# Will this change to a Trainium2 kernel pass its check?

The kernel runs 3 model parts in a row (tinystar, lstm, stablelm) on the 8 cores of one Trainium2 chip. It is written with Tile and Bass and kept as a source tree under src/, which a build step joins into one file. The check builds it, runs it in the instruction-level simulator with the race detector on, and compares the outputs with a reference. The source before the change passes.

## The change

~~~diff
--- a/src/duet.py
+++ b/src/duet.py
@@ -3,7 +3,6 @@
 from src.common.types import Act
 from src.common.warm import warm
 from src.lstm import cell, project, start, steps
-from src.lstm.config import EARLY
 from src.stablelm import attend, heads, load, output
 class Duet:
     def __init__(self, lanes, arena, c, ls, sl, keys, stream, exchange, ins, vectors):
@@ -22,7 +21,6 @@
     def drive(self, i, quarters, step=(0, 1)):
         return lambda s: cell.drive(s, self.arena, self.c, self.ls, i, quarters, step)
     def second_drive(self, s):
-        s.pe.wait(s.dve, s.dve.n)
         self.drive(0, range(4), (1,))(s)
     def columns(self, s):
         load.columns(s, self.arena, self.c, self.sl, 4)
@@ -31,13 +29,8 @@
             warm(s, self.arena, 5, self.c.ident[:], self.ls.w_back[:, 0, :], n)
             s.done(s.pe, self.c.ident)
         return piece
-    def by_step(self, n):
-        return lambda s: s.give(("inputs", n // 2, n % 2), s.dve, cell.by_step(s, s.dve, self.ls, n // 2, n % 2))
-    def own_inputs(self, i):
-        def piece(s):
-            s.sp.wait(s.dve, s.dve.n)
-            project.own_columns(s, self.c, self.ls, i, self.own)
-        return piece
+    def own_inputs(self, s):
+        project.own_columns(s, self.c, self.ls, s.dve)
     def product(self, i):
         return lambda s: project.product(s, self.arena, self.c, self.ls, i, 7)
     def turned_rows(self, i):
@@ -58,8 +51,6 @@
         return lambda s: self.decode.scores(s, g)
     def rows(self, *groups):
         return lambda s: self.decode.rows(s, *groups)
-    def exp(self, s):
-        self.c.table(s, Act.Exp)
     def weigh(self, g):
         return lambda s: self.decode.weigh(s, g)
     def spread(self, g):
@@ -67,34 +58,31 @@
     def pieces(self):
         low, high = (0, 1), (2, 3)
         return (
-            (self.second_drive, self.by_step(2), self.by_step(3), self.own_inputs(0), self.late(3), self.drive(1, low), self.turn(2)),
-            (self.drive(1, high), self.by_step(4), self.by_step(5), self.own_inputs(1), self.columns, self.late(3), self.drive(2, low)),
-            (self.product(0), self.drive(2, (2,)), self.first_rows, self.by_step(6), self.late(3), self.drive(2, (3,)),
+            (self.second_drive, self.late(3), self.drive(1, low), self.turn(2)),
+            (self.drive(1, high), self.own_inputs, self.columns, self.late(3), self.drive(2, low)),
+            (self.product(0), self.drive(2, (2,)), self.first_rows, self.late(3), self.drive(2, (3,)),
              self.turned_rows(0), self.turn(2), self.warm(4)),
-            (self.statistics, self.late(3), self.own_inputs(2), self.drive(3, range(4), (0,))),
-            (self.by_step(7), self.own_inputs(3), self.late(1), self.own_columns, self.qkv(0), self.drive(3, range(4), (1,)),
-             self.turn(2)),
+            (self.statistics, self.late(3), self.drive(3, range(4), (0,))),
+            (self.late(1), self.own_columns, self.qkv(0), self.drive(3, range(4), (1,)), self.turn(2)),
             (self.turn(2), self.late(4), self.qkv(1), self.turn(1), self.rotate, self.turn(1), self.warm(4)),
             (self.product(1), self.queries, self.decode.prepare, self.late(2), self.turn(4), self.scores(0), self.turned_rows(1),
              self.scores(1), self.rows(0)),
-            (self.late(4), self.product(2), self.rows(1), self.exp, self.scores(2), self.weigh(0), self.weigh(1),
+            (self.late(4), self.product(2), self.rows(1), self.scores(2), self.weigh(0), self.weigh(1),
              self.turned_rows(2), self.scores(3), self.rows(2, 3), self.spread(0), self.spread(1)),
         )
     def sends(self):
         ls, sl, gather = self.ls, self.sl, self.exchange.gather
-        inputs = lambda n: lambda: start.send_inputs(ls, self.exchange, n)
         rows = lambda i: lambda: self.outputs.rows(self.exchange, ls, i)
         tokens, store = lambda: self.outputs.tokens(self.exchange, ls), self.outputs
-        return ((inputs(4), inputs(5)), (tokens, inputs(6)), (lambda: gather(sl.x[:], ls.first[:]), inputs(7), store.store_tokens), (), (rows(0),), (),
+        return ((), (tokens,), (lambda: gather(sl.x[:], ls.first[:]), store.store_tokens), (), (rows(0),), (),
                 (rows(1), lambda: store.store_rows(0)), (rows(2),))
     def run(self, outputs):
         self.outputs = outputs
         lanes, arena, c, ls, sl = self.lanes, self.arena, self.c, self.ls, self.sl
-        for n in range(EARLY):
-            start.send_inputs(ls, self.exchange, n, hold=n == 1)
+        start.send_inputs(ls, self.exchange)
         with Section(lanes, "start_state") as s:
             start.start_state(s, arena, c, ls)
-            c.table(s, Act.Sigmoid)
+            c.table(s, Act.Exp)
             load.small(s, self.ins, sl, self.vectors)
             s.sp.wait(s.act, s.act.n)
             self.stream.pump(s, 2)
--- a/src/lstm/cell.py
+++ b/src/lstm/cell.py
@@ -1,4 +1,3 @@
-from src.common import moves
 from src.common.types import P, Act, Alu
 from src.lstm.config import CELL, FORGET, FT, IN, KT, OUT, SEQS
 def gate(arena, i, t, q, n=1):
@@ -8,25 +7,19 @@
     both = p.w_in[:, 0:2, :]
     s.dve.mark(s.lanes.nc.vector.tensor_tensor(both, both, p.w_in[:, FT:KT, :], Alu.add))
     s.hand(s.dve, p.w_in)
-def by_step(s, lane, p, i, t):
-    src = p.xt[2 * i + t]
-    view = src[:].rearrange("p r (f b) -> p f b r", f=FT)
-    n = moves.copy(s, lane, p.xs[i][:, t].rearrange("p f (b r) -> p f b r", r=8), view)
-    s.done(lane, p.xs[i], src)
-    return n
 def drive(s, arena, c, p, i, quarters, steps=(0, 1)):
     nc = s.lanes.nc
-    s.claim(s.pe, *(("inputs", i, t) for t in steps), ("gates", i % 2))
+    s.claim(s.pe, ("gates", i % 2))
     opens = lambda q, t: i > 0 and (q == IN if len(steps) == 2 else t == 0 and q in (IN, OUT))
     for q in quarters:
         for t in steps:
             out = gate(arena, i, t, q)
             for k in range(FT):
-                nc.tensor.matmul(out, lhsT=p.w_in[:, k, q * P:(q + 1) * P], rhs=p.xs[i][:, t, k, :], start=opens(q, t) and k == 0, stop=False,
+                nc.tensor.matmul(out, lhsT=p.w_in[:, k, q * P:(q + 1) * P], rhs=p.inputs(2 * i + t, k), start=opens(q, t) and k == 0, stop=False,
                                  skip_group_check=True)
             last = nc.tensor.matmul(out, lhsT=p.b_in[:, q * P:(q + 1) * P], rhs=c.ones[:, 0:SEQS], start=False, stop=False, skip_group_check=True)
     s.pe.mark(last)
-    s.done(s.pe, p.w_in, p.b_in, p.xs[i], c.ones, arena.pairs[i % 2])
+    s.done(s.pe, p.w_in, p.b_in, *(p.xt[min(2 * i + t, 1)] for t in steps), c.ones, arena.pairs[i % 2])
 def back(s, arena, p, i, t, state):
     nc, counts = s.lanes.nc, []
     for q in range(4):
@@ -43,22 +36,26 @@
     old, new = p.cell[t], p.cell[1 - t]
     flat = p.gate[:].rearrange("p q b -> p (q b)")
     s.act.wait(s.pe, most)
-    sig = s.act.mark(nc.scalar.activation(flat[:, 0:CELL * SEQS], gate(arena, i, t, IN, 2), Act.Sigmoid))
+    half = s.act.mark(nc.scalar.activation(flat[:, 0:CELL * SEQS], gate(arena, i, t, IN, 2), Act.Tanh, scale=0.5))
     tan = s.act.mark(nc.scalar.activation(p.gate[:, CELL, :], gate(arena, i, t, CELL), Act.Tanh))
-    s.dve.wait(s.act, sig)
-    s.dve.mark(nc.vector.tensor_tensor(p.prod[:, 1, :], p.gate[:, FORGET, :], old[:], Alu.mult))
+    s.dve.wait(s.act, half)
+    s.dve.mark(nc.vector.scalar_tensor_tensor(p.prod[:, 1, :], p.gate[:, FORGET, :], 1.0, old[:], Alu.add, Alu.mult))
     s.dve.wait(s.act, tan)
-    s.dve.mark(nc.vector.tensor_tensor(p.prod[:, 0, :], p.gate[:, IN, :], p.gate[:, CELL, :], Alu.mult))
+    s.dve.mark(nc.vector.scalar_tensor_tensor(p.prod[:, 0, :], p.gate[:, IN, :], 1.0, p.gate[:, CELL, :], Alu.add, Alu.mult))
     s.dve.wait_self()
-    n = s.dve.mark(nc.vector.tensor_tensor(new[:], p.prod[:, 0, :], p.prod[:, 1, :], Alu.add))
+    n = s.dve.mark(nc.vector.tensor_tensor(p.prod[:, 1, :], p.prod[:, 0, :], p.prod[:, 1, :], Alu.add))
     s.act.wait(s.pe, ready)
-    out = s.act.mark(nc.scalar.activation(p.gate[:, OUT, :], gate(arena, i, t, OUT), Act.Sigmoid))
+    out = s.act.mark(nc.scalar.activation(p.gate[:, OUT, :], gate(arena, i, t, OUT), Act.Tanh, scale=0.5))
     s.give(("gates", i % 2), s.act, out)
     s.done(s.act, arena.pairs[i % 2])
     s.act.wait(s.dve, n)
-    n = s.act.mark(nc.scalar.activation(p.prod[:, 0, :], new[:], Act.Tanh))
+    n = s.act.mark(nc.scalar.activation(p.prod[:, 0, :], p.prod[:, 1, :], Act.Tanh, scale=0.5))
+    s.dve.wait(s.act, out)
+    s.dve.mark(nc.vector.tensor_scalar(p.gate[:, OUT, :], p.gate[:, OUT, :], 0.5, 0.5, Alu.mult, Alu.add))
+    s.dve.mark(nc.vector.tensor_scalar(new[:], p.prod[:, 1, :], 0.5, None, Alu.mult))
     s.dve.wait(s.act, n)
-    s.hand(s.act, p.gate, p.prod, new)
+    s.dve.wait_self()
+    s.hand(s.act, p.gate, p.prod)
     s.dve.mark(nc.vector.tensor_tensor(p.send[t][:], p.gate[:, OUT, :], p.prod[:, 0, :], Alu.mult))
     s.hand(s.dve, p.send[t])
     s.hand(s.dve, p.gate, p.prod, *p.cell, skip=1)
--- a/src/lstm/config.py
+++ b/src/lstm/config.py
@@ -3,5 +3,5 @@
 FT = 6
 FIRST_I, PER = 32, 12
 IN, FORGET, CELL, OUT = range(4)
-EARLY = 4
+AHEAD = (1, STEPS - 1)
 
--- a/src/lstm/plan.py
+++ b/src/lstm/plan.py
@@ -1,14 +1,18 @@
 from src.common.types import BF16, F32, P
-from src.lstm.config import FT, HID, KT, PER, SEQS, STEPS
+from src.lstm.config import AHEAD, FT, HID, KT, PER, SEQS, STEPS
 class Plan:
+    def inputs(self, n, k):
+        src = self.xt[0] if n == 0 else self.xt[1]
+        return src[:].rearrange("p r (n f b) -> p n f r b", f=FT, b=PER)[:, max(n - 1, 0), k]
     def __init__(self, arena):
         early = arena.region("act", skip=3072)
-        self.xt = [early.take(f"ls_xt{n}", [P, 8, FT * PER], BF16) for n in range(STEPS)]
+        self.xt = [early.take(f"ls_xt{i}", [P, 8, n * FT * PER], BF16) for i, n in enumerate(AHEAD)]
         act = arena.region("act", skip=12 * 1024)
         self.state = [act.take(f"ls_state{i}", [P, 2, KT, SEQS], BF16) for i in range(4)]
+        h0t = act.at
         self.h0t = act.take("ls_h0t", [P, KT, SEQS], BF16)
-        self.xs = [act.take(f"ls_xs{i}", [P, 2, FT, SEQS], BF16) for i in range(4)]
-        self.xown = act.take("ls_xown", [P, STEPS, SEQS], BF16)
+        self.xown = arena.place("ls_xown", [P, STEPS, SEQS], BF16, h0t)
+        act = arena.region("act", skip=36 * 1024)
         self.send = [act.take(f"ls_send{i}", [P, SEQS], BF16) for i in range(2)]
         self.cell = [act.take(f"ls_cell{i}", [P, SEQS], F32) for i in range(2)]
         self.gate = act.take("ls_gate", [P, 4, SEQS], F32)
--- a/src/lstm/project.py
+++ b/src/lstm/project.py
@@ -1,10 +1,13 @@
 import concourse.bass as bass
 from src.common import moves
 from src.common.types import P, Alu
-from src.lstm.config import FT, KT, SEQS
-def own_columns(s, c, p, i, lane):
-    src = p.xs[i][:, :, bass.ds(c.pid % FT, 1), :].rearrange("p t f b -> p t (f b)")
-    s.load(lane, p.xown[:, 2 * i:2 * i + 2, :], src, p.xown, p.xs[i])
+from src.lstm.config import AHEAD, FT, KT, PER, SEQS
+def own_columns(s, c, p, lane):
+    for i, n in enumerate(AHEAD):
+        src = p.xt[i][:].rearrange("p r (n f b) -> p n f r b", f=FT, b=PER)[:, :, bass.ds(c.pid % FT, 1)]
+        out = p.xown[:, i:i + n, :].rearrange("p n (f r b) -> p n f r b", f=1, r=8)
+        lane.mark((s.lanes.nc.scalar.copy if lane is s.act else s.lanes.nc.vector.tensor_copy)(out, src))
+    s.done(lane, p.xown, *p.xt)
 def product(s, arena, c, p, i, bank):
     nc = s.lanes.nc
     ps = arena.bank(bank)[:, 0:2 * SEQS]
@@ -12,8 +15,11 @@
     for k in range(KT):
         last = nc.tensor.matmul(ps, lhsT=p.w_own[:, k, :], rhs=p.state[i][:, :, k, :], start=k == 0, stop=k == KT - 1)
     s.dve.wait(s.pe, s.pe.mark(last))
-    n = s.dve.mark(nc.vector.scalar_tensor_tensor(p.yt[:].rearrange("p t b -> p (t b)"), ps, p.b_own[:, 0:1],
-                                                  p.xown[:, 2 * i:2 * i + 2, :].rearrange("p t b -> p (t b)"), Alu.add, Alu.add))
+    by_core = lambda t: t.rearrange("p (r b) -> p r b", r=8)
+    for t in range(2):
+        out, x = p.yt[:, t, :].rearrange("p (b r) -> p r b", r=8), by_core(p.xown[:, 2 * i + t, :])
+        last = nc.vector.scalar_tensor_tensor(out, by_core(ps[:, t * SEQS:(t + 1) * SEQS]), p.b_own[:, 0:1], x, Alu.add, Alu.add)
+    n = s.dve.mark(last)
     s.give(bank, s.dve)
     s.give("yt", s.dve, n)
     s.done(s.pe, p.w_own, p.state[i], arena.pairs[bank // 2])
--- a/src/lstm/start.py
+++ b/src/lstm/start.py
@@ -1,7 +1,7 @@
 from src.common import moves
 from src.common.types import P
 from src.lstm import cell
-from src.lstm.config import FIRST_I, KT, PER, SEQS
+from src.lstm.config import AHEAD, FIRST_I, KT, PER, SEQS
 def turned(s, arena, c, p, ready):
     out = p.xsend[:].rearrange("p s f b -> p f s b")
     for h, (lane, first, n) in enumerate(((s.act, 0, 4), (s.dve, 4, 2))):
@@ -14,18 +14,23 @@
         s.done(lane, arena.pairs[3])
     s.done(s.dve, p.y0)
     s.done(s.pe, p.y0, c.ident, arena.pairs[3])
-def send_inputs(p, exchange, n, hold=False):
-    exchange.gather(p.xt[n][:], p.xsend[:, n].rearrange("p f b -> p (f b)"), hold=hold)
+def send_inputs(p, exchange):
+    first = 0
+    for xt, n in zip(p.xt, AHEAD):
+        exchange.gather(xt[:], p.xsend[:, first:first + n].rearrange("p n f b -> p (n f b)"))
+        first += n
 def start_state(s, arena, c, p):
     nc = s.lanes.nc
     ps = arena.bank16(4)
     n = moves.turn(s, c, ps, [p.h0[k // 4][:, k % 4 * P:(k % 4 + 1) * P] for k in range(KT)], slice(0, SEQS))
-    moves.copy_after(s, s.dve, p.h0t[:].rearrange("p k b -> p (k b)"), ps[:, 0:KT * SEQS], (s.pe, n))
+    by_core = lambda t: t.rearrange("p k (r b) -> p k r b", r=8)
+    natural = lambda t: t.rearrange("p (k b r) -> p k r b", r=8, b=PER)
+    moves.copy_after(s, s.dve, by_core(p.h0t[:]), natural(ps[:, 0:KT * SEQS]), (s.pe, n))
     s.hand(s.dve, p.h0t)
     ps = arena.bank16(5)
     nc.tensor.transpose(ps[:, 0:SEQS], p.c0[:], c.ident[0:SEQS, 0:SEQS])
     n = s.pe.mark(nc.tensor.transpose(ps[:, SEQS:SEQS + 1], p.b_row[:], c.ident[0:1, 0:1]))
-    moves.copy_after(s, s.act, p.cell[0][:], ps[:, 0:SEQS], (s.pe, n))
+    moves.copy_after(s, s.act, by_core(p.cell[0][:].unsqueeze(1)), natural(ps[:, 0:SEQS]), (s.pe, n))
     moves.copy(s, s.act, p.b_own[:], ps[:, SEQS:SEQS + 1])
     cell.fold(s, p)
     s.done(s.pe, *p.h0, p.c0, p.b_row, c.ident, arena.pairs[2])
--- a/src/lstm/steps.py
+++ b/src/lstm/steps.py
@@ -7,8 +7,6 @@
         if n == 0:
             state = p.h0t
             cell.back(s, arena, p, 0, 0, state)
-            ready, _ = (cell.by_step(s, s.dve, p, 0, k) for k in range(2))
-            s.pe.wait(s.dve, ready)
             cell.drive(s, arena, c, p, 0, (0, 1, 2), (0,))
             first = most = s.pe.n
             cell.drive(s, arena, c, p, 0, (3,), (0,))
--- a/src/schedule.py
+++ b/src/schedule.py
@@ -15,7 +15,7 @@
 from src.tinystar import layers as tinystar
 from src.tinystar import load as tinystar_load
 from src.tinystar.plan import Plan as TinystarPlan
-SENDS = 2 + 2 * 2 + STEPS + STEPS + 1 + 1 + STEPS // 2 + 2 + 2
+SENDS = 2 + 2 * 2 + 2 + STEPS + 1 + 1 + STEPS // 2 + 2 + 2
 DMAS = RING + 4
 def all_loads(ins, c, ts, ls, sl):
     first, second = tinystar_load.loads(ins, ts, 0), tinystar_load.loads(ins, ts, 1)
--- a/src/stablelm/plan.py
+++ b/src/stablelm/plan.py
@@ -28,11 +28,13 @@
         self.mv = early.take("sl_mv", [P, 2], F32)
         self.rstd = early.take("sl_rstd", [P, 1], F32)
         self.stat = early.take("sl_stat", [P, 8, GROUPS], F32)
-        early = arena.region("act", skip=3 * KB)
+        self.ht = arena.region("act", skip=26112).take("sl_ht", [P, KT, P], BF16)
+        early = arena.region("act", skip=26112 + 4 * KB)
         self.qkv = early.take("sl_qkv", [P, 3 * OWN], F32)
         self.rot = early.take("sl_rot", [P, 2, 8 * 2 * ROT], F32)
         self.qd = early.take("sl_qd", [P, OWN], BF16)
         self.qx = early.take("sl_qx", [P, 2, HEADS, BATCH], BF16)
+        assert early.at <= arena.region("act", skip=36 * KB).at
         late = arena.region("act", skip=8 * KB)
         self.y2all = [late.take(f"sl_y2all{i}", [P, 8, OWN], BF16) for i in range(2)]
         self.xn = arena.region("act", skip=43904).take("sl_xn", [P, HALF], BF16)
@@ -43,13 +45,12 @@
         self.px = [dead.take(f"sl_px{g}", [P, 2, 8, PER], BF16) for g in range(GROUPS)]
         self.conv = dead.take("sl_conv", [P, 2, P], F32)
         assert dead.at <= arena.region("const", skip=11 * KB).at
-        self.ht = arena.region("act", skip=26112).take("sl_ht", [P, KT, P], BF16)
         late = arena.region("act", skip=16 * KB)
         self.m1 = late.take("sl_m1", [P, HEADS, P], BF16)
         self.mix32 = late.take("sl_mix32", [P, OWN], F32)
         self.mixb = late.take("sl_mixb", [P, OWN], BF16)
         self.mixt = [late.take(f"sl_mixt{i}", [P, 2, P // 2], BF16) for i in range(2)]
         self.y2 = [late.take(f"sl_y2{i}", [P, OWN], BF16) for i in range(2)]
-        late = arena.region("act", skip=30 * KB)
+        late = arena.region("act", skip=3 * KB)
         self.mixall = [late.take(f"sl_mixall{i}", [P, 8, 2, P // 2], BF16) for i in range(2)]
 
~~~

## Review

The diff moves ls_xown, sl_qkv and sl_mixall inside the act region, so bytes may now be shared by live tiles. From the region and place calls in the plan hunks: where does each plan in src/ place tiles, and at which offsets of which region?

~~~text
$ grep -rnE 'region\(|\.place\(|skip=|def take|KB =' src
src/tinystar/start.py:30:    gap = arena.region("act", skip=36 * 1024).take("gap", [P, 2 * P], F32)
src/tinystar/plan.py:6:        act = arena.region("act")
src/tinystar/plan.py:11:        act = arena.region("act", skip=12 * 1024)
src/tinystar/plan.py:28:        self.htx = [arena.place(f"ts_htx{l}", [P, KT, P], BF16, at) for l, at in enumerate(wkv)]
src/tinystar/plan.py:29:        self.part, self.partx = (arena.place(f"ts_{name}", [P, D], BF16, pt + at) for name, at in (("part", 0), ("partx", 2048)))
src/tinystar/plan.py:34:        self.tokens = arena.region("act", skip=37 * 1024).take("ts_tokens", [P, D], BF16)
src/tinystar/plan.py:35:        const = arena.region("const", skip=2048)
src/tinystar/plan.py:37:        late = arena.region("act", skip=43904)
src/tinystar/plan.py:45:        ring = arena.region("ring")
src/common/arena.py:2:KB = 1024
src/common/arena.py:15:    def take(self, name, shape, dtype):
src/common/arena.py:22:        return self.arena.place(name, shape, dtype, at)
src/common/arena.py:31:    def region(self, name, skip=0):
src/common/stream.py:23:    def take(self):
src/common/order.py:45:    def hand(self, lane, *tensors, skip=0):
src/common/consts.py:7:        region = arena.region("const")
src/lstm/cell.py:64:    s.hand(s.dve, p.gate, p.prod, *p.cell, skip=1)
src/lstm/plan.py:5:        early = arena.region("act", skip=3072)
src/lstm/plan.py:7:        act = arena.region("act", skip=12 * 1024)
src/lstm/plan.py:19:        self.y0 = arena.region("act", skip=46080).take("y0", [P, FT * P], BF16)
src/lstm/plan.py:20:        const = arena.region("const", skip=11 * 1024)
src/lstm/plan.py:24:        raw = arena.region("raw")
src/lstm/plan.py:27:        self.h0 = [arena.region("ring", skip=(8 + 9 * i) * 1024).take(f"ls_h0{i}", [SEQS, HID // 2], BF16) for i in range(2)]
src/lstm/plan.py:28:        late = arena.region("ring", skip=62 * 1024)
src/stablelm/plan.py:3:KB = 1024
src/stablelm/plan.py:7:        const = arena.region("const", skip=14 * KB + 512)
src/stablelm/plan.py:16:        self.w = [arena.region("ring", skip=skip * KB).take(f"sl_w{n}", [P, KT, OWN], BF16) for n, skip in (("q", 0), ("k", 9), ("v", 54))]
src/stablelm/plan.py:17:        self.w_o = arena.region("ring", skip=9 * KB).take("sl_w_o", [P, KT, OWN], BF16)
src/stablelm/plan.py:18:        keys = arena.region("keys")
src/stablelm/plan.py:20:        keys = arena.region("keys", skip=P)
src/stablelm/plan.py:23:        self.values = [arena.region(name, skip=skip).take(f"sl_v{i}", [P, CHUNK, RUN], BF16) for i, (name, skip) in enumerate(places)]
src/stablelm/plan.py:24:        early = arena.region("act")
src/stablelm/plan.py:31:        early = arena.region("act", skip=3 * KB)
src/stablelm/plan.py:36:        late = arena.region("act", skip=8 * KB)
src/stablelm/plan.py:38:        self.xn = arena.region("act", skip=43904).take("sl_xn", [P, HALF], BF16)
src/stablelm/plan.py:39:        dead = arena.region("const", skip=2 * KB)
src/stablelm/plan.py:45:        assert dead.at <= arena.region("const", skip=11 * KB).at
src/stablelm/plan.py:46:        self.ht = arena.region("act", skip=26112).take("sl_ht", [P, KT, P], BF16)
src/stablelm/plan.py:47:        late = arena.region("act", skip=16 * KB)
src/stablelm/plan.py:53:        late = arena.region("act", skip=30 * KB)
(41 lines in all)
~~~

The grep listed the plans and their act offsets, but not the names behind each take nor how two names on the same bytes are ordered; the rule that orders hand, done and give stands in src/common/order.py, whose line 45 is in that list. How do hand, done, give, claim and mark order accesses to tiles?

~~~text
$ cat -n src/common/order.py | sed -n '1,80p'
1	class Lane:
2	    def __init__(self, engine, sem):
3	        self.engine, self.sem, self.n, self.seen = engine, sem, 0, {}
4	    def mark(self, inst, by=1):
5	        inst.then_inc(self.sem, by)
6	        self.n += by
7	        return self.n
8	    def wait(self, other, n):
9	        if n > self.seen.get(other, 0):
10	            self.engine.wait_ge(other.sem, n)
11	            self.seen[other] = n
12	    def wait_self(self):
13	        self.wait(self, self.n)
14	class Lanes:
15	    def __init__(self, tc, dmas):
16	        nc = tc.nc
17	        self.tc, self.nc = tc, nc
18	        self.spare = [tc.alloc_semaphore(f"dma{i}") for i in range(dmas)]
19	        self.pe = Lane(nc.tensor, tc.alloc_semaphore("lane_pe"))
20	        self.act = Lane(nc.scalar, tc.alloc_semaphore("lane_act"))
21	        self.dve = Lane(nc.vector, tc.alloc_semaphore("lane_dve"))
22	        self.pool = Lane(nc.gpsimd, tc.alloc_semaphore("lane_pool"))
23	        self.sp = Lane(nc.sync, None)
24	        self.dmas = []
25	    def dma(self):
26	        lane = Lane(None, self.spare.pop(0))
27	        self.dmas.append(lane)
28	        return lane
29	class Section:
30	    def __init__(self, lanes, name):
31	        self.lanes, self.name, self.keys, self.credits, self.arrivals = lanes, name, {}, {}, {}
32	        self.ends, self.hands, self.banks = {}, [], {}
33	        self.pe, self.act, self.dve, self.pool, self.sp = lanes.pe, lanes.act, lanes.dve, lanes.pool, lanes.sp
34	    def _all(self):
35	        return [self.pe, self.act, self.dve, self.pool, self.sp, *self.lanes.dmas]
36	    def __enter__(self):
37	        for lane in self._all():
38	            lane.n, lane.seen = 0, {}
39	        self.guard = self.lanes.tc.tile_critical(name=self.name, done=self.keys)
40	        self.guard.__enter__()
41	        return self
42	    def done(self, lane, *tensors):
43	        self.banks.update({(lane, t.name): (lane.n, t) for t in tensors if t.name.startswith("banks")})
44	        self.ends.setdefault(lane, {}).update((t.name, t) for t in tensors if not t.name.startswith("banks"))
45	    def hand(self, lane, *tensors, skip=0):
46	        self.hands.append((lane, lane.n + skip, tensors))
47	    def early(self, lane, *tensors):
48	        lane.engine.clobber_nop([lane.engine.lower_ap(t[:]) for t in tensors])
49	    def give(self, what, lane, n=None):
50	        self.credits.setdefault(what, []).append((lane, lane.n if n is None else n))
51	    def claim(self, lane, *what):
52	        for one in what:
53	            for other, n in self.credits.pop(one, ()):
54	                lane.wait(other, n)
55	    def arrived(self, lane, tensor):
56	        for dma, n in self.arrivals.get(tensor.name, ()):
57	            lane.wait(dma, n)
58	    def load(self, lane, out, in_, *tensors, engine=None, run=None):
59	        cap = {"max_dma_last_dim": run} if run else {}
60	        n = lane.mark((engine or self.lanes.nc.sync).dma_start(out=out, in_=in_, **cap), 16)
61	        if tensors:
62	            self.done(lane, *tensors)
63	        return n
64	    def __exit__(self, *args):
65	        if args[0] is None:
66	            for (lane, _), (n, bank) in self.banks.items():
67	                self.keys.setdefault((lane.sem, n), []).append(bank[:])
68	            for lane, n, tensors in self.hands:
69	                self.keys.setdefault((lane.sem, min(n, lane.n)), []).extend(t[:] for t in tensors)
70	            for lane in self._all():
71	                if lane.n:
72	                    self.keys.setdefault((lane.sem, lane.n), []).extend(t[:] for t in self.ends.get(lane, {}).values())
73	        return self.guard.__exit__(*args)
~~~

order.py lines 8-73 showed that hand records the lane count of that moment (plus skip), done records the section's last count (for banks tiles the count of that moment), and both become release points; lane.wait skips a count already seen. The state chain in cell.py now has new DVE reads of ls_gate and ls_prod and a deferred ls_cell write: which semaphore waits order each of those accesses?

~~~text
$ cat -n src/lstm/cell.py | sed -n '1,66p'
1	from src.common import moves
2	from src.common.types import P, Act, Alu
3	from src.lstm.config import CELL, FORGET, FT, IN, KT, OUT, SEQS
4	def gate(arena, i, t, q, n=1):
5	    bank = t if q < OUT else 1 - t
6	    return arena.bank(2 * (i % 2) + bank)[:, q * SEQS:(q + n) * SEQS]
7	def fold(s, p):
8	    both = p.w_in[:, 0:2, :]
9	    s.dve.mark(s.lanes.nc.vector.tensor_tensor(both, both, p.w_in[:, FT:KT, :], Alu.add))
10	    s.hand(s.dve, p.w_in)
11	def by_step(s, lane, p, i, t):
12	    src = p.xt[2 * i + t]
13	    view = src[:].rearrange("p r (f b) -> p f b r", f=FT)
14	    n = moves.copy(s, lane, p.xs[i][:, t].rearrange("p f (b r) -> p f b r", r=8), view)
15	    s.done(lane, p.xs[i], src)
16	    return n
17	def drive(s, arena, c, p, i, quarters, steps=(0, 1)):
18	    nc = s.lanes.nc
19	    s.claim(s.pe, *(("inputs", i, t) for t in steps), ("gates", i % 2))
20	    opens = lambda q, t: i > 0 and (q == IN if len(steps) == 2 else t == 0 and q in (IN, OUT))
21	    for q in quarters:
22	        for t in steps:
23	            out = gate(arena, i, t, q)
24	            for k in range(FT):
25	                nc.tensor.matmul(out, lhsT=p.w_in[:, k, q * P:(q + 1) * P], rhs=p.xs[i][:, t, k, :], start=opens(q, t) and k == 0, stop=False,
26	                                 skip_group_check=True)
27	            last = nc.tensor.matmul(out, lhsT=p.b_in[:, q * P:(q + 1) * P], rhs=c.ones[:, 0:SEQS], start=False, stop=False, skip_group_check=True)
28	    s.pe.mark(last)
29	    s.done(s.pe, p.w_in, p.b_in, p.xs[i], c.ones, arena.pairs[i % 2])
30	def back(s, arena, p, i, t, state):
31	    nc, counts = s.lanes.nc, []
32	    for q in range(4):
33	        for k in range(KT):
34	            last = nc.tensor.matmul(gate(arena, i, t, q), lhsT=p.w_back[:, k, q * P:(q + 1) * P], rhs=state[:, k, :],
35	                                    start=i + t == 0 and q in (IN, OUT) and k == 0, stop=k == KT - 1, skip_group_check=True)
36	            if (q, k) in ((IN, 0), (CELL, KT - 1), (OUT, KT - 1)):
37	                counts.append(s.pe.mark(last))
38	    s.done(s.pe, p.w_back, arena.pairs[i % 2])
39	    s.give(p.w_back.name, s.pe)
40	    return counts
41	def advance(s, arena, p, i, t, most, ready):
42	    nc = s.lanes.nc
43	    old, new = p.cell[t], p.cell[1 - t]
44	    flat = p.gate[:].rearrange("p q b -> p (q b)")
45	    s.act.wait(s.pe, most)
46	    sig = s.act.mark(nc.scalar.activation(flat[:, 0:CELL * SEQS], gate(arena, i, t, IN, 2), Act.Sigmoid))
47	    tan = s.act.mark(nc.scalar.activation(p.gate[:, CELL, :], gate(arena, i, t, CELL), Act.Tanh))
48	    s.dve.wait(s.act, sig)
49	    s.dve.mark(nc.vector.tensor_tensor(p.prod[:, 1, :], p.gate[:, FORGET, :], old[:], Alu.mult))
50	    s.dve.wait(s.act, tan)
51	    s.dve.mark(nc.vector.tensor_tensor(p.prod[:, 0, :], p.gate[:, IN, :], p.gate[:, CELL, :], Alu.mult))
52	    s.dve.wait_self()
53	    n = s.dve.mark(nc.vector.tensor_tensor(new[:], p.prod[:, 0, :], p.prod[:, 1, :], Alu.add))
54	    s.act.wait(s.pe, ready)
55	    out = s.act.mark(nc.scalar.activation(p.gate[:, OUT, :], gate(arena, i, t, OUT), Act.Sigmoid))
56	    s.give(("gates", i % 2), s.act, out)
57	    s.done(s.act, arena.pairs[i % 2])
58	    s.act.wait(s.dve, n)
59	    n = s.act.mark(nc.scalar.activation(p.prod[:, 0, :], new[:], Act.Tanh))
60	    s.dve.wait(s.act, n)
61	    s.hand(s.act, p.gate, p.prod, new)
62	    s.dve.mark(nc.vector.tensor_tensor(p.send[t][:], p.gate[:, OUT, :], p.prod[:, 0, :], Alu.mult))
63	    s.hand(s.dve, p.send[t])
64	    s.hand(s.dve, p.gate, p.prod, *p.cell, skip=1)
~~~

cell.py lines 47-61 showed a wait_self before the DVE sum of ls_prod; in the changed advance the DVE scaling of prod[:, 1, :] into ls_cell follows that sum with no wait_self between. Open: that read-after-write, and shared bytes at 3, 24, 25.5 and 29.5 KB. From the last hunk: which sl_ tiles lie at which act offsets?

~~~text
$ cat -n src/stablelm/plan.py | sed -n '1,57p'
1	from src.common.types import BF16, F32, P
2	from src.stablelm.config import BATCH, CHUNK, GROUPS, HALF, HEADS, KT, OWN, PER, ROT, RUN
3	KB = 1024
4	VALUES = (("ring", 45 * KB), ("ring", 18 * KB), ("ring", 27 * KB), ("ring", 36 * KB), ("raw", 0), ("ring", 0), ("keys", 0), ("keys", 8 * KB))
5	class Plan:
6	    def __init__(self, arena):
7	        const = arena.region("const", skip=14 * KB + 512)
8	        self.rows = const.take("sl_rows", [2 * KT, P], BF16)
9	        self.vec = const.take("sl_vec", [P, 2 * KT], F32)
10	        self.bias = const.take("sl_bias", [1, 3 * OWN], BF16)
11	        self.cs16 = const.take("sl_cs16", [P, 4, ROT], BF16)
12	        self.cs = const.take("sl_cs", [P, 4, ROT], F32)
13	        self.stack = const.take("sl_stack", [P, OWN // HEADS], BF16)
14	        self.place = const.take("sl_place", [P, PER], F32)
15	        self.quarter = const.take("sl_quarter", [P, GROUPS], F32)
16	        self.w = [arena.region("ring", skip=skip * KB).take(f"sl_w{n}", [P, KT, OWN], BF16) for n, skip in (("q", 0), ("k", 9), ("v", 54))]
17	        self.w_o = arena.region("ring", skip=9 * KB).take("sl_w_o", [P, KT, OWN], BF16)
18	        keys = arena.region("keys")
19	        self.keys = [keys.take(f"sl_k{i}", [P, CHUNK, P, 2], BF16) for i in range(BATCH // CHUNK)]
20	        keys = arena.region("keys", skip=P)
21	        self.raw = [keys.take(f"sl_raw{i}", [P, CHUNK, RUN], BF16) for i in range(BATCH // CHUNK)]
22	        places = [(name, skip + at) for name, skip in VALUES for at in (0, 4 * KB)]
23	        self.values = [arena.region(name, skip=skip).take(f"sl_v{i}", [P, CHUNK, RUN], BF16) for i, (name, skip) in enumerate(places)]
24	        early = arena.region("act")
25	        self.x = early.take("sl_x", [P, 8, P], BF16)
26	        self.xown = early.take("sl_xown", [P, OWN], BF16)
27	        self.st = early.take("sl_st", [P, 2, 6], F32)
28	        self.mv = early.take("sl_mv", [P, 2], F32)
29	        self.rstd = early.take("sl_rstd", [P, 1], F32)
30	        self.stat = early.take("sl_stat", [P, 8, GROUPS], F32)
31	        early = arena.region("act", skip=3 * KB)
32	        self.qkv = early.take("sl_qkv", [P, 3 * OWN], F32)
33	        self.rot = early.take("sl_rot", [P, 2, 8 * 2 * ROT], F32)
34	        self.qd = early.take("sl_qd", [P, OWN], BF16)
35	        self.qx = early.take("sl_qx", [P, 2, HEADS, BATCH], BF16)
36	        late = arena.region("act", skip=8 * KB)
37	        self.y2all = [late.take(f"sl_y2all{i}", [P, 8, OWN], BF16) for i in range(2)]
38	        self.xn = arena.region("act", skip=43904).take("sl_xn", [P, HALF], BF16)
39	        dead = arena.region("const", skip=2 * KB)
40	        self.scores = dead.take("sl_scores", [P, GROUPS, P], F32)
41	        self.back = dead.take("sl_back", [P, GROUPS, P], BF16)
42	        self.weights = dead.take("sl_weights", [P, GROUPS, P], BF16)
43	        self.px = [dead.take(f"sl_px{g}", [P, 2, 8, PER], BF16) for g in range(GROUPS)]
44	        self.conv = dead.take("sl_conv", [P, 2, P], F32)
45	        assert dead.at <= arena.region("const", skip=11 * KB).at
46	        self.ht = arena.region("act", skip=26112).take("sl_ht", [P, KT, P], BF16)
47	        late = arena.region("act", skip=16 * KB)
48	        self.m1 = late.take("sl_m1", [P, HEADS, P], BF16)
49	        self.mix32 = late.take("sl_mix32", [P, OWN], F32)
50	        self.mixb = late.take("sl_mixb", [P, OWN], BF16)
51	        self.mixt = [late.take(f"sl_mixt{i}", [P, 2, P // 2], BF16) for i in range(2)]
52	        self.y2 = [late.take(f"sl_y2{i}", [P, OWN], BF16) for i in range(2)]
53	        late = arena.region("act", skip=30 * KB)
54	        self.mixall = [late.take(f"sl_mixall{i}", [P, 8, 2, P // 2], BF16) for i in range(2)]
~~~

The changed advance in the diff leaves a DVE read of ls_prod behind a DVE write with no self wait, and cell.py line 52 suggests such waits matter. What do the docs say of order between two instructions on one engine and of the race detector?

~~~text
$ grep -rnE 'race detect|same engine|same-engine|in order|program order|pipelin|drain' docs
(library or docs, not printed)
~~~

The stablelm plan placed sl_x from act offset 0, sl_y2all at 8 KB, sl_m1 at 16 KB, sl_mixall at 30 KB. The docs search pointed to engines/02-vector-engine.md lines 313-354, on the flush behind each DVE op and on Vector pairs that no wait holds apart. Does anything there expose the sum into prod[:, 1, :] to the later scaling?

~~~text
$ cat -n docs/trainium-docs/engines/02-vector-engine.md | sed -n '313,372p'
(library or docs, not printed)
~~~

Line 325 of the page reports stale reads on trn2, with the default relaxed ordering, for two patterns of consecutive dependent DVE ops without a semaphore; a semaphore, a DVE op in between or a strict-ordering setting each cured them there, and raw Bass has to place the semaphore itself. Whether the checker accepts an op in between was not shown. The sum and the scaling have one DVE op between them. Which rule for same-engine read-after-write does the race detector in lib state?

~~~text
$ grep -rnE 'race.?detect|same.engine|RaceDetect|in-order engine|intervening' lib/concourse
(library or docs, not printed)
~~~

The lib search's printed lines listed simulator plumbing and race_detector.pyi, without stating a same-engine rule. Two DVE patterns of the diff hang on it: the scaling that reads prod[:, 1, :] with one op between, and product's first scalar_tensor_tensor, left unmarked before a marked second. Which docs lines say what the detector demands inside one engine?

~~~text
$ grep -rnE '(race detector|detector|race).{0,160}(same engine|same-engine|read-after-write|in order|one engine|own engine|same queue|unwaited|tile_critical)|(same engine|same-engine|read-after-write|one engine|own engine).{0,160}(race|detector|semaphore|wait)' docs
(library or docs, not printed)
~~~

Line 325 of the Vector page leaves the semaphore of a dependent DVE pair to the author of raw Bass code, and names no detector. From cell.py line 52: in which places does src/ put wait_self, and does any place that passes let a DVE op read what an earlier unwaited DVE op wrote, or leave a DVE op unmarked?

~~~text
$ grep -rnE 'wait_self|vector\.[a-z_]+\(|(dve|lane)\.wait\((s\.dve|lane)' src
src/tinystar/start.py:12:    s.dve.mark(nc.vector.memset(p.qt[E:P, :, :], 0.0))
src/tinystar/start.py:13:    s.dve.mark(nc.vector.memset(p.kt[E:P, :, :], 1.0))
src/tinystar/start.py:14:    s.dve.mark(nc.vector.memset(p.vt[:, :, E:], 1.0))
src/tinystar/start.py:18:    s.dve.mark(nc.vector.tensor_scalar(gap[:], gap[:], c.core[:, 0:1], 0.0, Alu.add, Alu.is_ge))
src/tinystar/start.py:19:    s.dve.wait_self()
src/tinystar/start.py:20:    n = s.dve.mark(nc.vector.tensor_scalar(p.mask[:], gap[:], 1.0, -NEG, Alu.subtract, Alu.mult))
src/tinystar/project.py:26:    s.dve.mark(s.lanes.nc.vector.tensor_scalar(p.kv[:], out, p.vec[l][:, B_KV:B_KV + 1], None, Alu.add))
src/tinystar/project.py:42:                lane.mark(nc.vector.tensor_scalar(dst, src, SCALE, bias, Alu.mult, Alu.add))
src/tinystar/ffn.py:25:        counts.append(s.dve.mark(nc.vector.tensor_tensor(p.x[h][:] if y is None else y[:, part], p.x[h][:], out, Alu.add)))
src/tinystar/ffn.py:27:            s.dve.wait_self()
src/tinystar/ffn.py:28:            s.dve.mark(nc.vector.bn_stats(p.st[:, h, :], p.x[h][:]))
src/tinystar/attend.py:51:        n = self.topped[g, m] = s.dve.mark(self.nc.vector.reduce_max(col, ps[:, 0:(2 * m + 2) * P], axis=Axis.X, negate=True))
src/tinystar/attend.py:102:        s.dve.mark(nc.vector.reciprocal(p.inv[:], ps[:, :, E]))
src/tinystar/attend.py:103:        s.dve.wait_self()
src/tinystar/attend.py:106:        self.divided[g] = s.dve.mark(nc.vector.tensor_tensor(p.quotient[:], ps[:, :, 0:E], p.inv[:].unsqueeze(2).to_broadcast([P, 4, E]), Alu.mult))
src/tinystar/load.py:37:    s.dve.wait(lane, lane.n)
src/tinystar/load.py:38:    s.dve.mark(nc.vector.tensor_copy(p.vec[l][:, 0:G_M], p.vec16[l][:]))
src/tinystar/load.py:40:    s.dve.mark(nc.vector.tensor_scalar(p.vec[l][:, B_Q:B_KV], ps[:, 0:HEADS], SCALE, None, Alu.mult))
src/tinystar/load.py:41:    s.dve.mark(nc.vector.tensor_copy(p.vec[l][:, B_KV:B_KV + 1], ps[:, HEADS:n]))
src/tinystar/load.py:44:    s.dve.mark(s.lanes.nc.vector.tensor_copy(p.vec[l][:, G_M:B_Q], p.other16[l][:]))
src/common/norm.py:6:        s.dve.mark(s.lanes.nc.vector.bn_stats(p.st[:, i, :], x))
src/common/norm.py:10:    s.dve.wait_self()
src/common/norm.py:11:    s.dve.mark(nc.vector.bn_aggr(p.mv[:], p.st[:]))
src/common/norm.py:12:    s.dve.wait_self()
src/common/norm.py:13:    s.dve.mark(nc.vector.tensor_scalar(p.rstd[:], p.mv[:, 1:2], eps, None, Alu.add))
src/common/norm.py:19:    return s.dve.mark(s.lanes.nc.vector.tensor_scalar(out, x, p.mv[:, 0:1], p.rstd[:, 0:1], Alu.subtract, Alu.mult))
src/common/norm.py:27:        return lane.mark(nc.vector.tensor_scalar(out, ps, gain, bias, Alu.mult, Alu.add))
src/common/order.py:12:    def wait_self(self):
src/common/consts.py:23:            s.dve.mark(nc.vector.memset(self.ones[:], 1.0))
src/common/consts.py:24:            n = s.dve.mark(nc.vector.memset(self.minus_half[:], -0.5))
src/common/consts.py:28:            s.dve.mark(nc.vector.tensor_copy(self.ident[:], ident32[:]))
src/lstm/project.py:15:    n = s.dve.mark(nc.vector.scalar_tensor_tensor(p.yt[:].rearrange("p t b -> p (t b)"), ps, p.b_own[:, 0:1],
src/lstm/cell.py:9:    s.dve.mark(s.lanes.nc.vector.tensor_tensor(both, both, p.w_in[:, FT:KT, :], Alu.add))
src/lstm/cell.py:49:    s.dve.mark(nc.vector.tensor_tensor(p.prod[:, 1, :], p.gate[:, FORGET, :], old[:], Alu.mult))
src/lstm/cell.py:51:    s.dve.mark(nc.vector.tensor_tensor(p.prod[:, 0, :], p.gate[:, IN, :], p.gate[:, CELL, :], Alu.mult))
src/lstm/cell.py:52:    s.dve.wait_self()
src/lstm/cell.py:53:    n = s.dve.mark(nc.vector.tensor_tensor(new[:], p.prod[:, 0, :], p.prod[:, 1, :], Alu.add))
src/lstm/cell.py:62:    s.dve.mark(nc.vector.tensor_tensor(p.send[t][:], p.gate[:, OUT, :], p.prod[:, 0, :], Alu.mult))
src/stablelm/output.py:14:        s.dve.mark(nc.vector.tensor_tensor(p.y2[half][rows, :], p.xown[rows, :], ps, Alu.add))
src/stablelm/attend.py:17:            s.dve.mark(self.nc.vector.memset(px[:], 0.0))
(78 lines in all)
~~~

The lines printed from src/ showed wait_self between dependent DVE ops in start.py, ffn.py, attend.py, norm.py and cell.py, with 38 of 78 lines unprinted, so no exception appeared. Back to race_detector.pyi, whose RaceDetector class begins at line 112: does its text say whether an instruction is ordered after an earlier unwaited one on its own engine?

~~~text
$ cat -n lib/concourse/race_detector.pyi | sed -n '108,180p'
(library or docs, not printed)
~~~

The stub lines 112-180 listed methods and gave no same-engine rule, so line 325 of the Vector page stays the stated rule. The layout hazards remain: ls_xown on ls_h0t, sl_qkv near 29.5 KB, sl_mixall over ls_xt. From the diff's hunks in src/duet.py: in which order and within which sections do the pieces touch those tiles?

~~~text
$ cat -n src/duet.py | sed -n '22,101p'
22	    def drive(self, i, quarters, step=(0, 1)):
23	        return lambda s: cell.drive(s, self.arena, self.c, self.ls, i, quarters, step)
24	    def second_drive(self, s):
25	        s.pe.wait(s.dve, s.dve.n)
26	        self.drive(0, range(4), (1,))(s)
27	    def columns(self, s):
28	        load.columns(s, self.arena, self.c, self.sl, 4)
29	    def warm(self, n):
30	        def piece(s):
31	            warm(s, self.arena, 5, self.c.ident[:], self.ls.w_back[:, 0, :], n)
32	            s.done(s.pe, self.c.ident)
33	        return piece
34	    def by_step(self, n):
35	        return lambda s: s.give(("inputs", n // 2, n % 2), s.dve, cell.by_step(s, s.dve, self.ls, n // 2, n % 2))
36	    def own_inputs(self, i):
37	        def piece(s):
38	            s.sp.wait(s.dve, s.dve.n)
39	            project.own_columns(s, self.c, self.ls, i, self.own)
40	        return piece
41	    def product(self, i):
42	        return lambda s: project.product(s, self.arena, self.c, self.ls, i, 7)
43	    def turned_rows(self, i):
44	        return lambda s: project.turned(s, self.arena, self.c, self.ls, i, 7)
45	    def first_rows(self, s):
46	        project.first_rows(s, self.arena, self.c, self.ls, 6)
47	    def statistics(self, s):
48	        heads.statistics(s, self.sl)
49	    def own_columns(self, s):
50	        load.own_input(s, self.c, self.sl, self.own)
51	    def qkv(self, part):
52	        return lambda s: heads.project(s, self.arena, self.c, self.sl, part)
53	    def rotate(self, s):
54	        heads.rotate(s, self.sl)
55	    def queries(self, s):
56	        heads.spread(s, self.arena, self.c, self.sl, self.decode)
57	    def scores(self, g):
58	        return lambda s: self.decode.scores(s, g)
59	    def rows(self, *groups):
60	        return lambda s: self.decode.rows(s, *groups)
61	    def exp(self, s):
62	        self.c.table(s, Act.Exp)
63	    def weigh(self, g):
64	        return lambda s: self.decode.weigh(s, g)
65	    def spread(self, g):
66	        return lambda s: self.decode.spread(s, g)
67	    def pieces(self):
68	        low, high = (0, 1), (2, 3)
69	        return (
70	            (self.second_drive, self.by_step(2), self.by_step(3), self.own_inputs(0), self.late(3), self.drive(1, low), self.turn(2)),
71	            (self.drive(1, high), self.by_step(4), self.by_step(5), self.own_inputs(1), self.columns, self.late(3), self.drive(2, low)),
72	            (self.product(0), self.drive(2, (2,)), self.first_rows, self.by_step(6), self.late(3), self.drive(2, (3,)),
73	             self.turned_rows(0), self.turn(2), self.warm(4)),
74	            (self.statistics, self.late(3), self.own_inputs(2), self.drive(3, range(4), (0,))),
75	            (self.by_step(7), self.own_inputs(3), self.late(1), self.own_columns, self.qkv(0), self.drive(3, range(4), (1,)),
76	             self.turn(2)),
77	            (self.turn(2), self.late(4), self.qkv(1), self.turn(1), self.rotate, self.turn(1), self.warm(4)),
78	            (self.product(1), self.queries, self.decode.prepare, self.late(2), self.turn(4), self.scores(0), self.turned_rows(1),
79	             self.scores(1), self.rows(0)),
80	            (self.late(4), self.product(2), self.rows(1), self.exp, self.scores(2), self.weigh(0), self.weigh(1),
81	             self.turned_rows(2), self.scores(3), self.rows(2, 3), self.spread(0), self.spread(1)),
82	        )
83	    def sends(self):
84	        ls, sl, gather = self.ls, self.sl, self.exchange.gather
85	        inputs = lambda n: lambda: start.send_inputs(ls, self.exchange, n)
86	        rows = lambda i: lambda: self.outputs.rows(self.exchange, ls, i)
87	        tokens, store = lambda: self.outputs.tokens(self.exchange, ls), self.outputs
88	        return ((inputs(4), inputs(5)), (tokens, inputs(6)), (lambda: gather(sl.x[:], ls.first[:]), inputs(7), store.store_tokens), (), (rows(0),), (),
89	                (rows(1), lambda: store.store_rows(0)), (rows(2),))
90	    def run(self, outputs):
91	        self.outputs = outputs
92	        lanes, arena, c, ls, sl = self.lanes, self.arena, self.c, self.ls, self.sl
93	        for n in range(EARLY):
94	            start.send_inputs(ls, self.exchange, n, hold=n == 1)
95	        with Section(lanes, "start_state") as s:
96	            start.start_state(s, arena, c, ls)
97	            c.table(s, Act.Sigmoid)
98	            load.small(s, self.ins, sl, self.vectors)
99	            s.sp.wait(s.act, s.act.n)
100	            self.stream.pump(s, 2)
101	            self.keys.turn(s, 4)
~~~

duet.py lines 67-82 showed own_inputs and Duet's drives in the piece tuples, while the diff's hunk in steps.py has further drive calls in step 0; section borders of the pieces were not shown. From the diff's hunk in src/lstm/steps.py: how are sections opened around a step, and does anything between the DVE sum and the ls_cell scaling in advance add an ordering wait?

~~~text
$ cat -n src/lstm/steps.py | sed -n '1,60p'
1	from src.common.order import Section
2	from src.lstm import cell
3	def run(lanes, arena, c, p, n, exchange, pieces, after):
4	    i, t = divmod(n, 2)
5	    with Section(lanes, f"step{n}") as s:
6	        s.early(s.pe, arena.pairs[i % 2])
7	        if n == 0:
8	            state = p.h0t
9	            cell.back(s, arena, p, 0, 0, state)
10	            ready, _ = (cell.by_step(s, s.dve, p, 0, k) for k in range(2))
11	            s.pe.wait(s.dve, ready)
12	            cell.drive(s, arena, c, p, 0, (0, 1, 2), (0,))
13	            first = most = s.pe.n
14	            cell.drive(s, arena, c, p, 0, (3,), (0,))
15	            ready = s.pe.n
16	            s.done(s.pe, state)
17	        else:
18	            state = p.state[(n - 1) // 2]
19	            first, most, ready = cell.back(s, arena, p, i, t, state[:, (n - 1) % 2])
20	            s.hand(s.pe, state)
21	        cell.advance(s, arena, p, i, t, most, ready)
22	        s.sp.wait(s.pe, first)
23	        for piece in pieces:
24	            piece(s)
25	    exchange.gather(p.state[i][:, t], p.send[t][:])
26	    for piece in after:
27	        piece()
~~~

steps.py line 21 runs advance in one section, ahead of the pieces of lines 23-24, and the diff's advance shows no DVE wait that covers the sum between it and the ls_cell scaling. Some bytes moved by the layout were not followed to every user and stay open. Does the check report the unwaited DVE read of prod[:, 1, :]?

## Verdict

1. The change makes gates tanh, reads ls_xt directly, moves act tiles and rewrites advance. 2. Before, cell.py line 52 waited before the DVE sum into new, and ACT waited for that sum (line 58). 3. Now the sum writes prod[:, 1, :] at count n. DVE then waits only for ACT's out, which ACT issues before act.wait(s.dve, n), so out proves nothing of the sum. One DVE op on ls_gate follows, then the scaling reads prod[:, 1, :] into new. The new wait_self and the wait for ACT's tanh come after that read. 4. order.py lines 8-13: a wait is emitted only where called, so marking adds none. steps.py line 21 keeps advance inside one Section, a tile_critical; 02-vector-engine.md line 325 says raw code must write the semaphore for a same-engine read-after-write. It also reports that one intervening DVE op cured the stale reads measured on trn2 with the default relaxed ordering; that the detector ignores this is likely, not read. 5. DVE's scaling of ls_gate is guarded by the wait for out; the later DVE read of ls_gate for the send and the next step's cell read by the late wait_self. 6. ls_xown over ls_h0t: own_inputs runs in step1, after step0's reads of h0t (steps.py lines 8-16), on DVE; Tile's ordering across sections was not read. 7. sl_mixall over ls_xt, sl_qkv at 30208 and product's unmarked first op remain open, weighed lower. The read in step 3 weighs most: likely a data race.

Forecast: data race.

## The check

~~~text
tile_stack_tinystar_lstm_stablelm.py: 35 modules, 1679 lines
E   concourse.bass_interp.WorkerRaceCondition: Worker process crashed during simulation: 1 (exit code 1), 2 (exit code 1), 3 (exit code 1), 4 (exit code 1), 5 (exit code 1), 6 (exit code 1), 7 (exit code 1), 8 (exit code 1)
E   Worker 1 raised bass_rust.RaceCondition: Single-core race (core 0)
E   READ(timed_kernel/ls_prod_156) without proper synchronization with prior op WRITE(timed_kernel/ls_prod_156) which is DVE instruction #152, but this READ is only synchronized with DVE instructions through #151.
E   Prior Instruction I-2710 : DVE TensorTensor wait:S[lane_dve]>=151 out=[dt.float32@timed_kernel/ls_prod_156_set+96:[[192, 128], [1, 96]]] in=[dt.float32@timed_kernel/ls_prod_156_set:[[192, 128], [1, 96]], dt.float32@timed_kernel/ls_prod_156_set+96:[[192, 128], [1, 96]]] op=AluOpType.add  update:S[lane_dve]++1 layer=timed_kernel
E   Current Instruction I-2717 : DVE TensorScalarPtr out=[dt.float32@timed_kernel/ls_cell1_154_set:[[96, 128], [1, 96]]] in=[dt.float32@timed_kernel/ls_prod_156_set+96:[[192, 128], [1, 96]], 0.5] op0=AluOpType.mult reverse0=False op1=AluOpType.bypass reverse1=False apply_transpose=False is_tensor_scalar_addr=False is_scalar_tensor_tensor=False is_tensor_tensor_scan=False negate_second_output=False  update:S[lane_dve]++1 layer=timed_kernel
E   Prior WRITE AP: PhysicalAccessPattern(ap=[[192, 128], [1, 96]], offset=96, dtype=dt.float32, dynamic_ap_info=None, memref='timed_kernel/ls_prod_156', memsetref='timed_kernel/ls_prod_156_set', shape_register=None, bass_ap=None)
E   Current READ AP: PhysicalAccessPattern(ap=[[192, 128], [1, 96]], offset=96, dtype=dt.float32, dynamic_ap_info=None, memref='timed_kernel/ls_prod_156', memsetref='timed_kernel/ls_prod_156_set', shape_register=None, bass_ap=None)
E   Shadow view of prior WRITE:970
E   Shadow view of current READ:970
E   Prior Instruction Traceback:
E     File "test_sim_stack_tinystar_lstm_stablelm.py", line 1161, in test_tile_stack_tinystar_lstm_stablelm
E       _rtest()
E     File "test_sim_stack_tinystar_lstm_stablelm.py", line 867, in test_tile_stack_tinystar_lstm_stablelm
E       _ret = tile_stack_tinystar_lstm_stablelm_kernel(tc, ins, outs)
E     File "src/main.py:10, in tile_stack_tinystar_lstm_stablelm_kernel
E       schedule__run(tc, ins, outs)
E     File "src/schedule.py:51, in schedule__run
E       duet__Duet(lanes, arena, c, ls, sl, keys, stream, exchange, ins, vectors).run(outputs)
E     File "src/duet.py:91, in run
E       lstm_steps__run(lanes, arena, c, ls, n, self.exchange, pieces, sends)
E     File "src/lstm/steps.py:19, in lstm_steps__run
E       lstm_cell__advance(s, arena, p, i, t, most, ready)
E     File "src/lstm/cell.py:46, in lstm_cell__advance
E       n = s.dve.mark(nc.vector.tensor_tensor(p.prod[:, 1, :], p.prod[:, 0, :], p.prod[:, 1, :], common_types__Alu.add))
E   Current Instruction Traceback:
E     File "test_sim_stack_tinystar_lstm_stablelm.py", line 1161, in test_tile_stack_tinystar_lstm_stablelm
E       _rtest()
E     File "test_sim_stack_tinystar_lstm_stablelm.py", line 867, in test_tile_stack_tinystar_lstm_stablelm
E       _ret = tile_stack_tinystar_lstm_stablelm_kernel(tc, ins, outs)
E     File "src/main.py:10, in tile_stack_tinystar_lstm_stablelm_kernel
E       schedule__run(tc, ins, outs)
E     File "src/schedule.py:51, in schedule__run
E       duet__Duet(lanes, arena, c, ls, sl, keys, stream, exchange, ins, vectors).run(outputs)
E     File "src/duet.py:91, in run
E       lstm_steps__run(lanes, arena, c, ls, n, self.exchange, pieces, sends)
E     File "src/lstm/steps.py:19, in lstm_steps__run
E       lstm_cell__advance(s, arena, p, i, t, most, ready)
E     File "src/lstm/cell.py:55, in lstm_cell__advance
E       s.dve.mark(nc.vector.tensor_scalar(new[:], p.prod[:, 1, :], 0.5, None, common_types__Alu.mult))
E   caused by RuntimeError: in instruction I-2717: OpDebugInfo(OpDebugInfoData { op_name: None, tensorizer_id: None, filename: Some("tile_stack_tinystar_lstm_stablelm.py"), lineno: Some(355), bass_funcname: Some("lstm_cell__advance"), kernel_name: Some("test_tile_stack_tinystar_lstm_stablelm:timed_kernel"), 
E   (The other workers' errors are in this exception's `raised`, and on stderr.)
1 failed
~~~

## Finding the cause

The check reported a single-core race: DVE TensorScalarPtr at cell.py line 55 reads prod[:, 1, :], synchronized through DVE 151, while the sum at line 46 is DVE 152. The open item on the detector is answered: it ignores the intervening op. What are the exact changed lines between the sum and the scaling?

~~~text
$ cat -n src/lstm/cell.py | sed -n '32,62p'
32	    s.give(p.w_back.name, s.pe)
33	    return counts
34	def advance(s, arena, p, i, t, most, ready):
35	    nc = s.lanes.nc
36	    old, new = p.cell[t], p.cell[1 - t]
37	    flat = p.gate[:].rearrange("p q b -> p (q b)")
38	    s.act.wait(s.pe, most)
39	    half = s.act.mark(nc.scalar.activation(flat[:, 0:CELL * SEQS], gate(arena, i, t, IN, 2), Act.Tanh, scale=0.5))
40	    tan = s.act.mark(nc.scalar.activation(p.gate[:, CELL, :], gate(arena, i, t, CELL), Act.Tanh))
41	    s.dve.wait(s.act, half)
42	    s.dve.mark(nc.vector.scalar_tensor_tensor(p.prod[:, 1, :], p.gate[:, FORGET, :], 1.0, old[:], Alu.add, Alu.mult))
43	    s.dve.wait(s.act, tan)
44	    s.dve.mark(nc.vector.scalar_tensor_tensor(p.prod[:, 0, :], p.gate[:, IN, :], 1.0, p.gate[:, CELL, :], Alu.add, Alu.mult))
45	    s.dve.wait_self()
46	    n = s.dve.mark(nc.vector.tensor_tensor(p.prod[:, 1, :], p.prod[:, 0, :], p.prod[:, 1, :], Alu.add))
47	    s.act.wait(s.pe, ready)
48	    out = s.act.mark(nc.scalar.activation(p.gate[:, OUT, :], gate(arena, i, t, OUT), Act.Tanh, scale=0.5))
49	    s.give(("gates", i % 2), s.act, out)
50	    s.done(s.act, arena.pairs[i % 2])
51	    s.act.wait(s.dve, n)
52	    n = s.act.mark(nc.scalar.activation(p.prod[:, 0, :], p.prod[:, 1, :], Act.Tanh, scale=0.5))
53	    s.dve.wait(s.act, out)
54	    s.dve.mark(nc.vector.tensor_scalar(p.gate[:, OUT, :], p.gate[:, OUT, :], 0.5, 0.5, Alu.mult, Alu.add))
55	    s.dve.mark(nc.vector.tensor_scalar(new[:], p.prod[:, 1, :], 0.5, None, Alu.mult))
56	    s.dve.wait(s.act, n)
57	    s.dve.wait_self()
58	    s.hand(s.act, p.gate, p.prod)
59	    s.dve.mark(nc.vector.tensor_tensor(p.send[t][:], p.gate[:, OUT, :], p.prod[:, 0, :], Alu.mult))
60	    s.hand(s.dve, p.send[t])
61	    s.hand(s.dve, p.gate, p.prod, *p.cell, skip=1)
~~~

Lines 46-55 of the changed cell.py gave the answer: between the sum and the scaling DVE has a wait for out and one marked op, and no wait on its own lane_dve; the wait on lane_dve at line 51 is ACT's. Does a wait_self directly ahead of line 55 clear the reported race, and does the check then report anything else?

The message names a READ of ls_prod by DVE TensorScalarPtr I-2717 (cell.py line 55) that is not synchronized with the WRITE by DVE TensorTensor I-2710 (line 46), which is DVE instruction 152; the read is known to follow DVE only through 151. The wait_self of line 45 supplied that 151, before the sum. After it DVE waits only for out (line 53), and ACT issues out at line 48, before its own wait for the sum at line 51, so out carries no knowledge of the sum. The change set this off by accumulating 2c into prod[:, 1, :] and halving it into new on the same engine at line 55, while the wait_self it added stands at line 57, after the read.

~~~diff
--- a/src/lstm/cell.py
+++ b/src/lstm/cell.py
@@ -52,6 +52,7 @@
     n = s.act.mark(nc.scalar.activation(p.prod[:, 0, :], p.prod[:, 1, :], Act.Tanh, scale=0.5))
     s.dve.wait(s.act, out)
     s.dve.mark(nc.vector.tensor_scalar(p.gate[:, OUT, :], p.gate[:, OUT, :], 0.5, 0.5, Alu.mult, Alu.add))
+    s.dve.wait_self()
     s.dve.mark(nc.vector.tensor_scalar(new[:], p.prod[:, 1, :], 0.5, None, Alu.mult))
     s.dve.wait(s.act, n)
     s.dve.wait_self()
~~~

The reported race on ls_prod should be gone, since DVE then waits for its own count, which includes the sum, before it reads prod[:, 1, :]. The check likely passes; the layout moves that were not followed to every user are the remaining risk.

~~~text
tile_stack_tinystar_lstm_stablelm.py: 35 modules, 1680 lines
Relative error of output 0 in the simulator: 4.581e-03
Relative error of output 1 in the simulator: 4.905e-03
Relative error of output 2 in the simulator: 5.984e-03
1 passed
~~~

## Why

In src/lstm/cell.py (lines of the failing version) the change lets DVE accumulate into ls_prod's prod[:, 1, :] (line 46) and then halve it into new, the next ls_cell (line 55). The wait_self of line 45 precedes the sum, and the added one at line 57 follows the halving. The wait for out at line 53 does not help, because ACT issues out at line 48, before it waits for the sum at line 51. The check reported the read as synchronized with DVE only through 151, while the sum was 152. One wait_self inserted directly before the halving made the check pass.

In advance, DVE reads of ls_prod values that DVE had written held with a DVE wait on lane_dve in between; the read with only another DVE op and a wait for out in between failed.

Read before the verdict: src/common/order.py:1-80, src/lstm/cell.py:1-66, src/stablelm/plan.py:1-57, docs/trainium-docs/engines/02-vector-engine.md:313-372, lib/concourse/race_detector.pyi:108-180, src/duet.py:22-101, src/lstm/steps.py:1-60.
